# Will this change to a Trainium2 kernel pass its check?

The kernel runs 3 model parts in a row (olmo, olmoed, whisper) on the 8 cores of one Trainium2 chip. It is written with Tile and Bass and kept as a source tree under src/, which a build step joins into one file. The check builds it, runs it in the instruction-level simulator with the race detector on, and compares the outputs with a reference. The source before the change passes.

## The change

~~~diff
--- a/src/olmo/stages.py
+++ b/src/olmo/stages.py
@@ -53,7 +53,7 @@
         query_or_key(k, k.bank(b, [P, CW], F32, f"k{i}"), "k", i)
     project(k, k.vps[0], "w_v", 0, range(0, 4))
     sent = send_statistics(k, 6)
-    k.stream(k.gu_loads[:5], behind=sent, depth=DEPTH)
+    k.stream(k.gu_loads[:4], behind=sent, depth=DEPTH)
     project(k, k.vps[0], "w_v", 0, range(4, KT))
     k.nc.scalar.copy(k.v[0][:], k.vps[0][:])
 def attention(k):
@@ -102,7 +102,7 @@
     o_project(k, 0, (4, 5))
     keep_warm(k, 3, 6)
     o_project(k, 1, (4, 5))
-    k.stream(k.gu_loads[5:] + k.down_loads, behind=k.ex.gate("y0"), depth=DEPTH)
+    k.stream(k.gu_loads[4:] + k.down_loads, behind=k.ex.gate("y0"), depth=DEPTH)
     x_part(k, 1, (6, 7, 4, 5))
     keep_warm_in(k, 14, k.x2ps[1, 0][:])
 def hidden(k):
--- a/src/olmoed/loads.py
+++ b/src/olmoed/loads.py
@@ -38,7 +38,7 @@
         n = 4 if x < XT - 1 else 2
         for i in range(0, 4, n):
             t = k.tile(f"wd{x}_{i}", [128, n, DT], area=area, at=at + i)
-            loads.append(Load((t, src[:, i : i + n]), piece=2048))
+            loads.append(Load((t, src[:, i : i + n])))
             for j in range(n):
                 k.wd[x, i + j] = t[:, j]
     return loads
--- a/src/olmoed/stages.py
+++ b/src/olmoed/stages.py
@@ -58,5 +58,4 @@
     gate_up_half(k, 1, wait=WAIT_UP)
     hidden(k)
     exchange_hidden(k)
-    keep_warm(k, 46, "warm")
 
--- a/src/schedule.py
+++ b/src/schedule.py
@@ -1,6 +1,7 @@
 from src.common.handover import add_halves, store, store_slots, sums_to_all, sums_to_rank0
 from src.common.isa import P
 from src.common.order import follow
+from src.common.products import keep_warm
 from src.olmo import plan as olmo_plan
 from src.olmo import stages as olmo_stages
 from src.olmo.config import D
@@ -29,12 +30,12 @@
         olmo_stages.output_projection(olmo)
         olmoed_constants(olmoed)
         heads = olmoed_loads.attention_loads(olmoed)
-        olmoed.stream([olmoed_loads.small_load(olmoed), *heads[:4]])
+        olmoed.stream([olmoed_loads.small_load(olmoed), *heads[:5]])
         olmo_stages.hidden(olmo)
         sent = olmo_stages.first_sums(olmo)
-        olmoed.stream(heads[4:5], behind=sent)
+        olmoed.stream(heads[5:6], behind=sent)
         sent = olmo_stages.first_rows(olmo, olmoed.x)
-        olmoed.stream(heads[5:] + olmoed_loads.expert_loads(olmoed), behind=sent)
+        olmoed.stream(heads[6:] + olmoed_loads.expert_loads(olmoed), behind=sent)
         olmoed_plan.receive(olmoed, olmo)
         olmoed_stages.prepare(olmoed)
         olmoed_stages.attention(olmoed)
@@ -52,6 +53,7 @@
     return sums
 def run_olmoed(olmo, olmoed, whisper, sums):
     overflow(olmoed)
+    keep_warm(olmoed, 40, "warm")
     with olmoed.ex.phase(olmoed_plan.SUMS, sums):
         vector_tiles(whisper)
         whisper.stream(whisper_loads.first_loads(whisper))
--- a/src/whisper/cross_kv.py
+++ b/src/whisper/cross_kv.py
@@ -7,8 +7,8 @@
 class CrossKV:
     def __init__(self, k):
         self.k, self.fill, self.n, self.keys_done, self.tiles = k, k.fill, 0, False, 0
-        self.memT = k.tile("memT", [128, KT, KEYS], area="later")
-        self.KTp = k.tile("KTp", [128, 3, KEYS], area="later")
+        self.memT = k.tile("memT", [128, KT, KEYS], area="later", at=44)
+        self.KTp = k.tile("KTp", [128, 3, KEYS], area="later", at=59)
         k.nc.gpsimd.memset(self.KTp[0:64, 2, :], 0.0)
         unit = {"T": self.mem_tiles, "K": self.keys, "H": self.last_head_keys, "V": self.values}
         for what in PLAN["kv_order"].split():
--- a/src/whisper/loads.py
+++ b/src/whisper/loads.py
@@ -16,22 +16,19 @@
     return [(t, out, src[lo:hi, :, :]) for out, lo, hi in cuts]
 def first_loads(k):
     k.maps("mem_raw")
-    return [Load(*gb_parts(k, "a"), *row_parts(k, "b_k", "b_v", "b_q", "b_o"))]
+    small = Load(*gb_parts(k, "a"), *row_parts(k, "b_k", "b_v", "b_q", "b_o"), *vbias_parts(k))
+    piece = PLAN["piece"]
+    return [small, audio(k, (0, 1), piece), audio(k, (2, 3), piece), weight(k, "w_ck", piece), audio(k, (4, 5), piece)]
 def input_loads(k):
     return [
         weight(k, "w_k"),
         weight(k, "w_v"),
         weight(k, "w_q"),
-        Load(*gb_parts(k, "cm"), *row_parts(k, "b_cq", "b_co", "b_down"), *vbias_parts(k)),
-        weight(k, "w_ck"),
-        audio(k, (0,)),
-        audio(k, (1,)),
-        audio(k, (2,)),
+        Load(*gb_parts(k, "cm"), *row_parts(k, "b_cq", "b_co", "b_down")),
         Load(*out_parts(k, "w_o")),
-        audio(k, (3, 4), piece=PLAN["piece"]),
     ]
 def query_loads(k):
-    return [audio(k, (5,), piece=PLAN["piece"]), weight(k, "w_cq", piece=PLAN["piece"])]
+    return [weight(k, "w_cq", piece=PLAN["piece"])]
 def value_loads(k):
     t, src = k.tile("w_up", [128, KT, HID], area="later"), by_partition(k.ins["w_up"])
     up = [(t, t[:, i:i + 2, :], src[:, i:i + 2, :]) for i in range(0, KT, 2)]
--- a/src/whisper/plan.py
+++ b/src/whisper/plan.py
@@ -29,8 +29,8 @@
     sets=("mix", "x1", "maxima", "outputs", "mixA", "mixB", "x2", "down0", "down1", "rows"),
 )
 PLAN = {
-    "warm0": 33, "warm_a": 3, "qkvw": 4, "e3w": 14, "e4w": 17, "e5w": 2, "ln_m": 4,
-    "e1": 10, "e2": 21, "ln_c": 3, "cq": 2, "per_pair": 2,
+    "warm0": 6, "warm_a": 3, "qkvw": 4, "e3w": 14, "e4w": 17, "e5w": 2, "ln_m": 4,
+    "e0": 22, "e1": 4, "e2": 6, "ln_c": 3, "cq": 2, "per_pair": 2,
     "rescale_at": 5,
     "piece": 1280,
     "kv_order": "T00 T01 T10 T11 T20 T21 K00 T30 K01 T31 K02 K03 T40 K04 T41 K05 K06 T50 K07 T51 K08 K09 "
--- a/src/whisper/stages.py
+++ b/src/whisper/stages.py
@@ -27,13 +27,15 @@
 def start(k):
     k.fill = Fill()
     k.gb_a = gain_bias_evac(k, "a", gain_bias_rows(k, "a", "k0"))[0]
+    k.kv = CrossKV(k)
+    k.fill.emit(PLAN["e0"])
+    k.fill.flush()
     keep_warm(k, PLAN["warm0"], "S1")
 def first_norm(k):
     hT = ln_input(k)
     copy_x_own(k)
     return hT
 def self_attention_half(k, hT):
-    k.kv = CrossKV(k)
     keep_warm(k, PLAN["warm_a"], "S1")
     qkv = project_qkv(k, hT)
     keep_warm(k, PLAN["qkvw"], "S1", 256)
~~~

## Review

The change moves loads, the building of the CrossKV tiles and a keep_warm to other places in the order. To begin: how does src/schedule.py order the three kernels, and where is each Whisper stage called relative to the OLMoE phase?

~~~text
$ cat -n src/schedule.py | sed -n '1,80p'
1	from src.common.handover import add_halves, store, store_slots, sums_to_all, sums_to_rank0
2	from src.common.isa import P
3	from src.common.order import follow
4	from src.olmo import plan as olmo_plan
5	from src.olmo import stages as olmo_stages
6	from src.olmo.config import D
7	from src.olmoed import loads as olmoed_loads
8	from src.olmoed import plan as olmoed_plan
9	from src.olmoed import stages as olmoed_stages
10	from src.olmoed.constants import constants as olmoed_constants
11	from src.olmoed.down import down
12	from src.olmoed.overflow import overflow
13	from src.whisper import loads as whisper_loads
14	from src.whisper import plan as whisper_plan
15	from src.whisper import stages as whisper_stages
16	from src.whisper.config import T as TEXT
17	from src.whisper.masks import fills_on_pool, masks_on_pool
18	from src.whisper.vectors import vector_tiles
19	def run(olmo, olmoed, whisper):
20	    olmoed.tile("x", [P, D], area="x")
21	    sums = run_olmo(olmo, olmoed, whisper)
22	    run_olmoed(olmo, olmoed, whisper, sums)
23	    run_whisper(olmo, olmoed, whisper)
24	def run_olmo(olmo, olmoed, whisper):
25	    with olmo.ex.phase(olmo_plan.PHASE, [*olmo_plan.PHASE.tiles(olmo), olmoed.x]):
26	        olmo_stages.start(olmo)
27	        olmo_stages.queries_keys_values(olmo)
28	        olmo_stages.attention(olmo)
29	        olmo_stages.output_projection(olmo)
30	        olmoed_constants(olmoed)
31	        heads = olmoed_loads.attention_loads(olmoed)
32	        olmoed.stream([olmoed_loads.small_load(olmoed), *heads[:4]])
33	        olmo_stages.hidden(olmo)
34	        sent = olmo_stages.first_sums(olmo)
35	        olmoed.stream(heads[4:5], behind=sent)
36	        sent = olmo_stages.first_rows(olmo, olmoed.x)
37	        olmoed.stream(heads[5:] + olmoed_loads.expert_loads(olmoed), behind=sent)
38	        olmoed_plan.receive(olmoed, olmo)
39	        olmoed_stages.prepare(olmoed)
40	        olmoed_stages.attention(olmoed)
41	        olmoed_stages.partial_rows(olmoed)
42	        olmoed_stages.routing(olmoed)
43	        olmoed.stream(olmoed_loads.late_expert_loads(olmoed))
44	        olmoed_stages.finished_rows(olmoed)
45	        olmo_stages.last_rows(olmo)
46	        olmoed.stream(olmoed_loads.down_loads(olmoed, range(5)))
47	        masks_on_pool(whisper)
48	        sums = olmoed_plan.SUMS.tiles(olmoed)
49	        olmoed.nc.gpsimd.memset(olmoed.halves[TEXT:, 1:], 0.0)
50	        olmoed_stages.experts(olmoed)
51	        whisper_stages.prepare(whisper)
52	    return sums
53	def run_olmoed(olmo, olmoed, whisper, sums):
54	    overflow(olmoed)
55	    with olmoed.ex.phase(olmoed_plan.SUMS, sums):
56	        vector_tiles(whisper)
57	        whisper.stream(whisper_loads.first_loads(whisper))
58	        down(olmoed)
59	        sums_to_all(olmoed, olmoed.y, olmoed.halves, TEXT)
60	        fills_on_pool(whisper)
61	        sent = olmoed.ex.let_go(olmoed.y[0:1, 0:1])
62	        whisper.stream(whisper_loads.input_loads(whisper), behind=sent)
63	        whisper_stages.start(whisper)
64	        whisper.tile("x", [P, D], area="x")
65	        add_halves(olmoed, olmoed.halves, whisper.x, range(3), slice(0, TEXT))
66	        sums_to_rank0(olmoed, olmoed.y, olmoed.halves, TEXT)
67	def run_whisper(olmo, olmoed, whisper):
68	    with whisper.ex.phase(whisper_plan.PHASE, whisper_stages.receive_buffers(whisper)):
69	        hT = whisper_stages.first_norm(whisper)
70	        add_halves(olmoed, olmoed.halves, whisper.x, (3,), slice(0, TEXT))
71	        add_halves(olmoed, olmoed.halves, whisper.x, range(4), slice(TEXT, P))
72	        whisper_stages.self_attention_half(whisper, hT)
73	        whisper_stages.cross_attention_half(whisper)
74	        whisper_stages.last_norm(whisper)
75	        stores = [
76	            store(olmo, olmo.out[0:P, :], olmoed.x[:], whisper.nc.sync),
77	            store_slots(olmo, olmo.out[P:, :], olmo.out_all, whisper.nc.sync),
78	            store(olmoed, olmoed.out[:, :], whisper.x[:], whisper.nc.sync),
79	        ]
80	        follow(whisper.tc, stores[0].ins, whisper.gates["ln_m"], "stores behind an exchange")
~~~

Which source files exist in src/, so that the tile allocator and the Whisper stages can be found?

~~~text
$ wc -l src/*
     1 src/NAME
   206 src/build.py
    54 src/common/arena.py
    33 src/common/constants.py
    88 src/common/exchange.py
    16 src/common/handover.py
    20 src/common/isa.py
    12 src/common/norms.py
    43 src/common/order.py
    27 src/common/place.py
    37 src/common/products.py
    35 src/common/program.py
    28 src/common/rope.py
    27 src/common/route.py
    14 src/common/softmax.py
    42 src/common/stream.py
    24 src/main.py
    53 src/olmo/attention.py
    19 src/olmo/config.py
    28 src/olmo/constants.py
    61 src/olmo/ffn.py
    19 src/olmo/final.py
    41 src/olmo/loads.py
    51 src/olmo/oproj.py
    39 src/olmo/plan.py
    34 src/olmo/qkv.py
   149 src/olmo/stages.py
    61 src/olmoed/attention.py
    24 src/olmoed/config.py
    36 src/olmoed/constants.py
    57 src/olmoed/down.py
    60 src/olmoed/experts.py
    58 src/olmoed/loads.py
    15 src/olmoed/outproj.py
    69 src/olmoed/overflow.py
    42 src/olmoed/plan.py
    16 src/olmoed/qkv.py
    44 src/olmoed/routing.py
    61 src/olmoed/stages.py
    82 src/schedule.py
    19 src/whisper/config.py
   122 src/whisper/cross_attn.py
    76 src/whisper/cross_kv.py
    62 src/whisper/layernorm.py
    41 src/whisper/loads.py
    31 src/whisper/masks.py
    41 src/whisper/mlp.py
    40 src/whisper/plan.py
    84 src/whisper/self_attn.py
    56 src/whisper/stages.py
    41 src/whisper/vectors.py
  2439 total
~~~

schedule.py lines 55 to 66 show first_loads streamed before down and whisper_stages.start inside the SUMS phase. How does arena.py place a tile with area and at, and does it check overlap with live tiles?

~~~text
$ cat -n src/common/arena.py | sed -n '1,54p'
1	from itertools import combinations, cycle
2	from typing import NamedTuple
3	from concourse import mybir
4	from src.common.isa import BF, F32, PSUM
5	KIB = 1024
6	ZONES = {"low": (0, 64), "mid": (64, 32), "high": (96, 32), "turn": (128, 32), "const": (160, 8), "rest": (168, 39.75)}
7	BANK_BYTES = 2048
8	class Span(NamedTuple):
9	    zone: str
10	    lo: float = 0
11	    size: float | None = None
12	    over: tuple = ()
13	    def range(self):
14	        start, whole = ZONES[self.zone]
15	        first = int((start + self.lo) * KIB)
16	        return first, first + int((whole - self.lo if self.size is None else self.size) * KIB)
17	def check_areas(layer, spans):
18	    for m, n in combinations(spans, 2):
19	        (a, b), (c, d) = spans[m].range(), spans[n].range()
20	        assert b <= c or d <= a or m in spans[n].over or n in spans[m].over, f"{layer}: areas {m} and {n} share bytes"
21	class Area:
22	    def __init__(self, pool, name, span):
23	        self.pool, self.name, self.places = pool, name, {}
24	        self.lo, self.hi = span.range()
25	        self.next = self.lo
26	    def tile(self, name, shape, dtype=BF, at=None):
27	        size = mybir.dt.size(dtype)
28	        for n in shape[1:]:
29	            size *= n
30	        size = -(-size // 32) * 32
31	        if at is not None:
32	            offset = self.lo + int(at * KIB)
33	        else:
34	            offset, room = self.places.setdefault(name, (self.next, size))
35	            assert size <= room, f"{name}: the first tile of this name was smaller"
36	            self.next = max(self.next, offset + room)
37	        assert self.lo <= offset and offset + size <= self.hi, f"{name}: area {self.name} is {offset + size - self.hi} bytes too small"
38	        return self.pool.tile(shape, dtype, name=name, tag=f"{name}_{offset}", offset=offset)
39	class Arena:
40	    def __init__(self, tc, stack):
41	        self.sbuf = stack.enter_context(tc.tile_pool(name="arena", bufs=1))
42	        self.psum = stack.enter_context(tc.tile_pool(name="banks", bufs=1, space=PSUM))
43	    def areas(self, layer, spans):
44	        check_areas(layer, spans)
45	        return {name: Area(self.sbuf, f"{layer}.{name}", span) for name, span in spans.items()}
46	    def bank(self, i, shape, dtype=F32, name="ps"):
47	        return self.psum.tile(shape, dtype, name=f"{name}_b{i}", tag=f"{name}_b{i}", offset=BANK_BYTES * i)
48	class Banks:
49	    def __init__(self, arena, names, turn):
50	        self.arena, self.names, self.turn = arena, names, cycle(turn)
51	    def tile(self, at, shape, dtype=F32, name="ps"):
52	        return self.arena.bank(self.names.get(at, at), shape, dtype, name)
53	    def next(self, shape, dtype=F32):
54	        return self.arena.bank(next(self.turn), shape, dtype)
~~~

The CrossKV work moves earlier. Which PSUM banks, inputs and engines do the units of CrossKV use in cross_kv.py?

~~~text
$ cat -n src/whisper/cross_kv.py | sed -n '1,76p'
1	from src.common.isa import AF, BF
2	from src.common.order import apart
3	from src.common.products import contract, copies, transposes
4	from src.whisper.config import GH, KEYS, KT
5	from src.whisper.plan import PLAN
6	from src.whisper.vectors import vbias_columns
7	class CrossKV:
8	    def __init__(self, k):
9	        self.k, self.fill, self.n, self.keys_done, self.tiles = k, k.fill, 0, False, 0
10	        self.memT = k.tile("memT", [128, KT, KEYS], area="later")
11	        self.KTp = k.tile("KTp", [128, 3, KEYS], area="later")
12	        k.nc.gpsimd.memset(self.KTp[0:64, 2, :], 0.0)
13	        unit = {"T": self.mem_tiles, "K": self.keys, "H": self.last_head_keys, "V": self.values}
14	        for what in PLAN["kv_order"].split():
15	            self.fill.add(unit[what[0]], int(what[1]), int(what[2:] or 0))
16	    def need_keys(self):
17	        while not self.keys_done:
18	            self.fill.emit(1)
19	        self.fill.flush()
20	    def need_values(self, t):
21	        while self.tiles <= t:
22	            self.fill.emit(1)
23	        if self.tiles == t + 1:
24	            self.fill.flush()
25	    def frames(self, half):
26	        return slice(384 * half, 384 * half + 384)
27	    def mem_tiles(self, t, half):
28	        k = self.k
29	        at = f"k{(2 * t + half) % 3}" if t < 3 else f"S{t % 2}{'ab'[half]}"
30	        ps = k.bank(at, [128, 5, 128], BF, "memT_ps")
31	        transposes(k, ps, [k.mem_raw[t][:, 5 * half + i::KT] for i in range(5)])
32	        self.fill.flush()
33	        [copy] = copies(k, "DA"[half])
34	        self.fill.later(copy, self.memT[:, 5 * half:5 * half + 5, 128 * t:128 * t + 128], ps[:])
35	    def keys(self, half, i):
36	        k, nc, frames = self.k, self.k.nc, self.frames(half)
37	        if i == 0:
38	            self.fill.flush()
39	            self.kp = [k.bank((("k0", "k1"), ("k2", "t0"))[half][p], name="k_ps") for p in range(2)]
40	        for p, ps in enumerate(self.kp):
41	            weight = k.w_ck[:, i, 128 * p:128 * p + 128]
42	            nc.tensor.matmul(ps[:, 0:384], weight, self.memT[:, i, frames], start=(i == 0), stop=(i == KT - 1))
43	        if i == KT - 1:
44	            if half == 0:
45	                vbias_columns(k, "t0")
46	            for p, ps in enumerate(self.kp):
47	                self.fill.later(nc.scalar.activation, self.KTp[:, p, frames], ps[:, 0:384], AF.Identity, bias=k.vb[:, p:p + 1])
48	    def last_head_keys(self, first, _):
49	        k, nc = self.k, self.k.nc
50	        if first == 0:
51	            self.k4 = k.bank("k0", name="k4_ps")
52	        for i in (first, first + 1):
53	            for half in range(2):
54	                out, frames = self.k4[64 * half:64 * half + 64, 0:384], self.memT[:, i, self.frames(half)]
55	                nc.tensor.matmul(out, k.w_ck[:, i, 256:320], frames, start=(i == 0), stop=(i == KT - 1))
56	        if first == KT - 2:
57	            self.keys_done = True
58	            for half in range(2):
59	                rows = slice(64 * half, 64 * half + 64)
60	                dst = self.KTp[64:128, 2, self.frames(half)]
61	                self.fill.later(nc.scalar.activation, dst, self.k4[rows, 0:384], AF.Identity, bias=k.vb[rows, 2:3])
62	    def values(self, t, part):
63	        k = self.k
64	        if part == 0:
65	            self.fill.flush()
66	            self.n += 1
67	            self.vp = k.bank(f"k{self.n % 2}", name="v_ps")
68	        ps, steps = self.vp, range(5 * part, 5 * part + 5)
69	        contract(k, ps[:, 0:320], lambda i: self.memT[:, i, 128 * t:128 * t + 128], lambda i: k.w_cv[:, i, :], steps, part == 0, part == 1)
70	        if part == 1:
71	            self.tiles += 1
72	            [copy] = copies(k, PLAN["v_evac"][t])
73	            self.fill.later(self.store_values, copy, t, ps)
74	    def store_values(self, copy, t, ps):
75	        evac = copy(self.k.Vaug[:, t, :, 0:64], ps[:, 0:320].rearrange("p (h d) -> p h d", h=GH))
76	        apart(self.k, evac, self.k.ones_fill[t], "values and ones are alternating columns, which Tile takes as one span")
~~~

The change edits whisper/stages.py at start. Which Whisper stages come in which order, and where are the fill units emitted now?

~~~text
$ cat -n src/whisper/stages.py | sed -n '1,56p'
1	from src.common.order import Fill
2	from src.common.place import Side
3	from src.common.products import keep_warm
4	from src.whisper.config import HALF, T
5	from src.whisper.cross_attn import cross_attention, cross_maxima, cross_output, cross_queries
6	from src.whisper.cross_kv import CrossKV
7	from src.whisper.layernorm import ln_gathered, ln_input
8	from src.whisper.loads import down_loads, query_loads, value_loads
9	from src.whisper.masks import build_perm, copy_x_own, finish_masks
10	from src.whisper.mlp import mlp
11	from src.whisper.plan import PHASE, PLAN
12	from src.whisper.self_attn import project_qkv, self_attention, self_output
13	from src.whisper.vectors import gain_bias_evac, gain_bias_rows
14	def receive_buffers(k):
15	    shared = PHASE.tiles(k)
16	    for t, n in ((k.recs_f, 3), (k.recmA, 1), (k.recmB, 2)):
17	        k.nc.gpsimd.memset(t[:, 8 * n * HALF:], 0.0)
18	    k.recs = k.recs_f[:, 0:24 * HALF].rearrange("p (r c) -> p r c", r=8)
19	    k.recd = (k.recd0[:], k.recd1[:])
20	    k.nc.gpsimd.memset(k.recf[:, 1:], 0.0)
21	    return shared
22	def prepare(k):
23	    k.maps("gates")
24	    k.side = Side(k, "const")
25	    build_perm(k)
26	    finish_masks(k)
27	def start(k):
28	    k.fill = Fill()
29	    k.gb_a = gain_bias_evac(k, "a", gain_bias_rows(k, "a", "k0"))[0]
30	    keep_warm(k, PLAN["warm0"], "S1")
31	def first_norm(k):
32	    hT = ln_input(k)
33	    copy_x_own(k)
34	    return hT
35	def self_attention_half(k, hT):
36	    k.kv = CrossKV(k)
37	    keep_warm(k, PLAN["warm_a"], "S1")
38	    qkv = project_qkv(k, hT)
39	    keep_warm(k, PLAN["qkvw"], "S1", 256)
40	    self_attention(k, *qkv)
41	    k.stream(query_loads(k), behind=k.gates["mix"])
42	    k.fill.emit(PLAN["e1"])
43	    self_output(k)
44	    k.fill.emit(PLAN["e2"])
45	def cross_attention_half(k):
46	    hT = ln_gathered(k, k.rec1, k.gb_c, k.perm[:], "c")
47	    k.stream(value_loads(k), behind=k.gates["ln_c"])
48	    cross_queries(k, hT)
49	    diag = cross_maxima(k)
50	    k.stream(down_loads(k), behind=k.gates["maxima"])
51	    cross_attention(k, diag)
52	    cross_output(k)
53	def last_norm(k):
54	    k.hT_m = ln_gathered(k, k.rec2, k.gb_m, k.c.ident[0:T, 0:T], "m")
55	def last_product(k):
56	    mlp(k, k.hT_m)
~~~

The new offsets 44 and 59 and the plan keys are set against a table. What does whisper/plan.py hold for areas, kv_order and the banks?

~~~text
$ cat -n src/whisper/plan.py | sed -n '1,40p'
1	from src.common.arena import Span
2	from src.common.exchange import Phase
3	from src.common.isa import F32
4	from src.whisper.config import COLS, GH, HALF, PAD, T
5	AREAS = {
6	    "early": Span("mid", 0, 64),
7	    "later": Span("low"),
8	    "act": Span("turn", 12),
9	    "act_m": Span("turn", 0, 8),
10	    "x": Span("turn", 8, 4),
11	    "const": Span("rest", 4, 4),
12	    "act_c": Span("rest", 8, 14),
13	    "recv": Span("rest", 23.75),
14	}
15	EARLY = ("w_k", "w_v", "w_q", "w_ck", "w_cq", "w_o")
16	BANK = {"k0": 0, "k1": 1, "k2": 2, "t0": 3, "S0": 4, "S0a": 4, "S0b": 5, "S1": 6, "S1a": 6, "S1b": 7}
17	PHASE = Phase(
18	    "recv",
19	    {
20	        **{name: ([128, n * (8 * HALF + PAD)],) for name, n in (("recs_f", 3), ("recmA", 1), ("recmB", 2))},
21	        "rec1": ([T, 8, 86], F32),
22	        "mrec": ([T, GH], F32),
23	        "orec": ([128, GH, HALF],),
24	        "rec2": ([T, 8, 86], F32),
25	        "recd0": ([T, 8, COLS // 2],),
26	        "recd1": ([T, 8, COLS // 2],),
27	        "recf": ([T, 8, COLS],),
28	    },
29	    sets=("mix", "x1", "maxima", "outputs", "mixA", "mixB", "x2", "down0", "down1", "rows"),
30	)
31	PLAN = {
32	    "warm0": 33, "warm_a": 3, "qkvw": 4, "e3w": 14, "e4w": 17, "e5w": 2, "ln_m": 4,
33	    "e1": 10, "e2": 21, "ln_c": 3, "cq": 2, "per_pair": 2,
34	    "rescale_at": 5,
35	    "piece": 1280,
36	    "kv_order": "T00 T01 T10 T11 T20 T21 K00 T30 K01 T31 K02 K03 T40 K04 T41 K05 K06 T50 K07 T51 K08 K09 "
37	                "K10 K11 K12 K13 K14 K15 K16 K17 K18 K19 H0 H2 H4 H6 H8 "
38	                "V00 V01 V10 V11 V20 V21 V30 V31 V40 V41 V50 V51",
39	    "v_evac": "AAADDD",
40	}
~~~

stages.py shows CrossKV built in self_attention_half at line 36 before the change. In vectors.py, which tiles, banks and sequences do vector_tiles, gain_bias_rows, vbias_parts and vbias_columns use?

~~~text
$ cat -n src/whisper/vectors.py | sed -n '1,41p'
1	from src.common.isa import BF, F32
2	from src.common.products import row_on_all, transposes
3	from src.common.stream import as_row
4	from src.whisper.config import COLS, D, KT
5	ROWS = {"b_k": 320, "b_q": 320, "b_v": 320, "b_o": COLS, "b_co": COLS, "b_down": COLS, "b_cq": 320}
6	def vector_tiles(k):
7	    k.gb_rows = {t: k.tile("gb_" + t, [2 * len(t), D], area="early") for t in ("a", "cm")}
8	    k.row = {n: k.tile("row_" + n, [1, w], area="early") for n, w in ROWS.items()}
9	    k.nc.vector.memset(k.tile("vbias", [20, 128], area="early")[:], 0.0)
10	def gb_parts(k, t):
11	    names = [p + c for c in t for p in ("g_", "b_")]
12	    return [(k.gb_rows[t], k.gb_rows[t][i:i + 1, :], as_row(k.ins[n])) for i, n in enumerate(names)]
13	def row_parts(k, *names):
14	    return [(k.row[n], as_row(k.ins[n])) for n in names]
15	def vbias_parts(k):
16	    t, ck = k.vbias, k.ins["b_ck"]
17	    parts = [(t, t[0:2, :], ck[0:256].rearrange("(k p) -> k p", p=128))]
18	    for half in range(2):
19	        parts.append((t, t[2:3, 64 * half:64 * half + 64], ck[256:320].rearrange("(o n) -> o n", o=1)))
20	    parts.append((t, t[3:8, :], k.ins["b_up"][:].rearrange("(k p) -> k p", p=128)))
21	    src = k.ins["b_cv"][:].rearrange("(g c) -> g c", g=4)
22	    for b in range(3):
23	        w = 128 if b < 2 else 64
24	        parts.append((t, t[8 + 4 * b:12 + 4 * b, 0:w], src[:, 128 * b:128 * b + w]))
25	    return parts
26	def gain_bias_rows(k, t, at):
27	    n = 2 * len(t)
28	    ps = k.bank(at, [128, KT, n], BF, "gbT_" + t)
29	    transposes(k, ps, [k.gb_rows[t][:, i::KT] for i in range(KT)], k.c.ident[0:n, 0:n])
30	    return ps
31	def gain_bias_evac(k, t, ps):
32	    gb = k.tile("gbf_" + t, [128, 2 * len(t), KT], F32, "const")
33	    k.nc.vector.tensor_copy(gb[:], ps[:].rearrange("p k i -> p i k"))
34	    return [(gb[:, 2 * i, :], gb[:, 2 * i + 1, :]) for i in range(len(t))]
35	def vbias_columns(k, at):
36	    ps = k.bank(at, [128, 20], BF, "vbT")
37	    k.nc.tensor.transpose(ps[:], k.vbias[:], k.c.ident[0:20, 0:20])
38	    k.nc.vector.tensor_copy(k.tile("vb", [128, 8], F32, "const")[:], ps[:, 0:8])
39	    k.nc.vector.tensor_copy(k.tile("bcv", [128, 12], area="const")[:], ps[:, 8:20])
40	def open_with_bias(k, ps, name):
41	    row_on_all(k, ps, k.row[name][:, 0:ps.free_size()], stop=False)
~~~

Which areas, banks and phases does src/olmoed/plan.py define, whose bytes the new Whisper tiles may share?

~~~text
$ cat -n src/olmoed/plan.py | sed -n '1,42p'
1	from src.common.arena import Span
2	from src.common.exchange import Phase
3	from src.common.isa import CORES
4	from src.olmo.plan import flat
5	from src.olmoed.config import DT, F, T, TEAM
6	AREAS = {
7	    "low": Span("low"),
8	    "mid": Span("mid"),
9	    "attn": Span("high"),
10	    "high": Span("high", over=("attn",)),
11	    "const": Span("const", 5.75, 2.25),
12	    "early": Span("mid", 0, 16, over=("mid",)),
13	    "xT": Span("turn", 0, 4),
14	    "junk": Span("turn", 12, 4),
15	    "rows": Span("turn", 20, 4),
16	    "hidden": Span("turn", 0, 8, over=("xT",)),
17	    "over_a": Span("mid", 0, 20, over=("mid", "early")),
18	    "over_c": Span("mid", 20, 8, over=("mid",)),
19	    "tail": Span("turn", 8, 4),
20	    "turn": Span("turn", 12, over=("junk", "rows")),
21	    "x": Span("rest", 0, 4),
22	    "slots": Span("rest", 22.5, 3.5),
23	    "out": Span("rest", 26, 4),
24	    "over_b": Span("rest", 26, 12.75, over=("out",)),
25	    "late": Span("rest", 26, 12.75, over=("out", "over_b")),
26	    "cols": Span("rest", 38.75, 1),
27	}
28	GATE_UP_AT = {
29	    ("w_gate", 0): [("low", 8 * e) for e in range(4)],
30	    ("w_up", 0): [("low", 32 + 8 * e) for e in range(4)],
31	    ("w_gate", 1): (("mid", 16), ("mid", 24), ("high", 0), ("high", 8)),
32	    ("w_up", 1): (("high", 16), ("high", 24), ("mid", 0), ("mid", 8)),
33	}
34	DOWN_AT = [("turn", 4 * x) for x in range(5)] + [("low", 4 * x) for x in range(11)]
35	TURN = (0, 1, 2, 3, 4)
36	BANK = {"warm": 5, "sums0": 6, "sums1": 7}
37	def receive(k, before):
38	    k.st_every = before.ssq_all[0 : 2 * CORES]
39	    k.parts, k.x2, k.x2_tile = flat(before.y_all1), flat(before.y_all0), before.y_all0
40	    k.hid_all = k.parts.rearrange("p (r f) -> p r f", r=TEAM)
41	OVERFLOW = Phase("over_c", {"over_every": ([128, CORES, F],)}, sets=("over",))
42	SUMS = Phase("hidden", {"halves": ([T, CORES, DT],)}, sets=("y", "y_rest"))
~~~

cross_kv.py uses fill.add, emit, later and flush. What does Fill in order.py do when emit is called before the other stages?

~~~text
$ cat -n src/common/order.py | sed -n '1,43p'
1	from concourse import mybir
2	class Pipeline:
3	    def __init__(self, k, name, *hops):
4	        self.sems = {h: k.tc.alloc_semaphore(f"{name}_{h}") for h in hops}
5	        self.count, self.done = dict.fromkeys(hops, 0), {}
6	        self.section = k.tc.tile_critical(name=name, done=self.done)
7	    def __enter__(self):
8	        self.section.__enter__()
9	        return self
10	    def __exit__(self, *error):
11	        for hop, n in self.count.items():
12	            self.done.setdefault((self.sems[hop], n), [])
13	        return self.section.__exit__(*error)
14	    def signal(self, hop, instruction, tiles=()):
15	        instruction.then_inc(self.sems[hop], 1)
16	        self.count[hop] += 1
17	        if tiles:
18	            self.done[self.sems[hop], self.count[hop]] = list(tiles)
19	    def wait(self, engine, hop, count=None):
20	        engine.wait_ge(self.sems[hop], self.count[hop] if count is None else count)
21	class Fill:
22	    def __init__(self):
23	        self.units, self.late = [], []
24	    def add(self, fn, *args):
25	        self.units.append((fn, args))
26	    def emit(self, n):
27	        for _ in range(min(n, len(self.units))):
28	            fn, args = self.units.pop(0)
29	            fn(*args)
30	    def drain(self):
31	        self.emit(len(self.units))
32	        self.flush()
33	    def later(self, fn, *args, **how):
34	        self.late.append((fn, args, how))
35	    def flush(self):
36	        while self.late:
37	            fn, args, how = self.late.pop(0)
38	            fn(*args, **how)
39	def follow(tc, later, earlier, why):
40	    sync = mybir.DependencyInfo(mybir.DependencyClass.Sync, mybir.DependencyReason.DATA)
41	    tc.add_manual_dep(later, earlier.ins.name, sync, reason=why)
42	def apart(k, a, b, why):
43	    k.tc.declare_no_dep(a.ins, b.ins, reason=why)
~~~

cross_kv.py lines 39 to 42 keep banks k2 and t0 open over K10 to K19. Under the new counts K10 to K13 come before self_output; which banks do project_qkv, self_attention and self_output take?

~~~text
$ cat -n src/whisper/self_attn.py | sed -n '1,80p'
1	from src.common.exchange import GATHER
2	from src.common.isa import ALU, F32, bcast_lead, bcast_mid
3	from src.common.products import contract
4	from src.common.softmax import exponents, inverse_ln, row_max
5	from src.whisper.config import COLS, GH, HALF, KT, PAIR_AT, T
6	from src.whisper.layernorm import residual_payload, split_residual
7	from src.whisper.vectors import gain_bias_evac, gain_bias_rows, open_with_bias
8	def project_qkv(k, hTs):
9	    nc, (flat, hT) = k.nc, hTs
10	    k_ps, v_ps = k.bank("S0a", name="k_s_ps"), k.bank("S0b", name="v_s_ps")
11	    pk = k_ps[:, 0:3 * T].rearrange("p (a t) -> p a t", a=3)
12	    q_ps = k.bank("t0", name="q_s_ps")
13	    pq = q_ps[:, 0:3 * HALF].rearrange("p (a t) -> p a t", a=3)
14	    def proj(ps, n, w, t):
15	        for p, at in enumerate(PAIR_AT):
16	            nc.tensor.matmul(ps[:, p, :], k.row[n][:, at:at + 128], k.c.ones[0:1, 0:t], start=True, stop=False)
17	            contract(k, ps[:, p, :], lambda i: w[:, i, at:at + 128], lambda i: hT[:, i, 0:t], range(KT), first=False)
18	    kT = k.tile("kT", [128, 3, T], area="act")
19	    v = k.tile("v", [T, GH + 1, 64], area="act")
20	    nc.gpsimd.memset(v[:, GH, :], 0.0)
21	    proj(pk, "b_k", k.w_k, T)
22	    nc.scalar.copy(kT[:], pk[:])
23	    open_with_bias(k, v_ps[:, 0:320], "b_v")
24	    contract(k, v_ps[:, 0:320], lambda i: flat[:, T * i:T * i + 128], lambda i: k.w_v[:, i, :], range(KT), first=False)
25	    nc.scalar.copy(v[:, 0:GH, :], v_ps[0:T, 0:320].rearrange("t (h d) -> t h d", h=GH))
26	    proj(pq, "b_q", k.w_q, HALF)
27	    nc.vector.tensor_scalar(k.QBs[64:128, :, 1, :], pq[64:128, :, :], 0.125, None, ALU.mult)
28	    nc.scalar.mul(k.QBs[0:64, 0:2, 0, :], pq[0:64, 0:2, :], 0.125)
29	    return kT, v
30	def diagonals(k, ident, x, name):
31	    n = x.shape[0]
32	    d = k.tile(name, [n, GH, n], area="act")
33	    k.nc.vector.tensor_tensor(d[:], bcast_lead(ident, GH), bcast_mid(x[:], n), ALU.mult)
34	    return d
35	def head_at(h):
36	    return (h // 2, h % 2) if h < 4 else (2, 1)
37	def self_attention(k, kT, v):
38	    nc, QB, ident, ones = k.nc, k.QBs, k.c.ident, k.c.ones
39	    s_ps, t_ps = k.bank("S1a", name="sa_ps"), k.bank("S1b", name="st_s_ps")
40	    s5 = s_ps[0:HALF, 0:GH * T].rearrange("q (h k) -> q h k", h=GH)
41	    nc.tensor.matmul(s5[:], ident[0:HALF, 0:HALF], bcast_lead(k.maskq[:], GH), start=True, stop=False)
42	    for h in range(GH):
43	        p, s = head_at(h)
44	        nc.tensor.matmul(s5[:, h, :], QB[:, p, s, :], kT[:, p, :], start=False, stop=(h == GH - 1))
45	    gb = gain_bias_rows(k, "cm", "k1")
46	    nm = k.tile("nm_s", [HALF, GH], F32, "const")
47	    row_max(k, nm[:], s5[:])
48	    diag = diagonals(k, ident[0:HALF, 0:HALF], nm, "diag_s")
49	    k.gb_c, k.gb_m = gain_bias_evac(k, "cm", gb)
50	    tq = GH * HALF
51	    t5 = t_ps[0:T, 0:tq]
52	    nc.tensor.matmul(t5.rearrange("k (h q) -> k h q", h=GH), ident[0:T, 0:T], bcast_lead(k.maskk[:], GH), start=True, stop=False)
53	    for p in range(3):
54	        q = QB[:, p, p // 2:, :].rearrange("d s t -> d (s t)")
55	        nc.tensor.matmul(t5[:, 2 * HALF * p:min(2 * HALF * (p + 1), tq)], kT[:, p, :], q, start=False, stop=False)
56	    nc.tensor.matmul(t5, ones[0:HALF, 0:T], diag[:].rearrange("q h t -> q (h t)"), start=False, stop=True)
57	    pT = k.tile("pT_s", [T, GH, HALF], area="act")
58	    exponents(k, pT[:], t5.rearrange("k (h q) -> k h q", h=GH))
59	    O, L = k.bank("S0a", [128, 3, HALF], name="o_s_ps"), k.bank("S0b", [128, 3, HALF], name="l_s_ps")
60	    def per_head(dst, src):
61	        for h in range(GH):
62	            lo, n = 64 * (h % 2), (1 if h < 4 else 2)
63	            nc.tensor.matmul(dst[lo:lo + 64 * n, h // 2, :], src(h, n), pT[:, h, :], start=True, stop=True)
64	    rl = k.tile("rl_s", [128, 3, HALF], F32, "act")
65	    per_head(L, lambda h, n: ones[0:T, 0:64 * n])
66	    inverse = inverse_ln(k, rl[:], L[:])
67	    next(inverse)
68	    per_head(O, lambda h, n: v[:, h:h + n, :].rearrange("t h d -> t (h d)"))
69	    next(inverse)
70	    k.gates["mix"] = nc.vector.tensor_tensor(k.mix[:].rearrange("p t b -> p b t"), O[:], rl[:], ALU.mult)
71	    k.ex.swap(k.recs, k.mix[:].rearrange("p t b -> p (t b)"), "mix", repeat=GATHER)
72	def self_output(k):
73	    nc = k.nc
74	    yps = k.bank("t0", name="y1_ps")
75	    y, at = yps[:, 0:COLS], [(g, b) for g in range(4) for b in range(3)]
76	    open_with_bias(k, y, "b_o")
77	    nc.tensor.matmul(y, k.c.ident[0:T, :], k.x_own[:], start=False, stop=False)
78	    mixT = lambda i: k.recs_f[:, 288 * at[i][0] + at[i][1]:288 * at[i][0] + at[i][1] + 3 * 127 + 1:3]
79	    contract(k, y, mixT, lambda i: k.w_o[:, *at[i], :], range(len(at)), first=False)
80	    pay = residual_payload(k, yps[0:T, 0:COLS], "1")
~~~

self_attn.py line 74 takes t0 (bank 3) in self_output. The new counts reach K09 at unit 22, then e1=4 emits K10 to K13, which open k_ps on t0; e2 continues it with K14. The library's rule for a replaced tile was not read; it stays likely. The open accumulation on t0 weighs most. Does the check on the changed kernel end in a cycle of waits?

## Verdict

1. The change emits CrossKV units in start: e0=22, then e1=4 before self_output and e2=6 after it.
2. In kv_order, K09 is unit 22, so e0 ends there. The four units of e1 are K10 to K13; K14 follows in e2.
3. K10 allocates k_ps on k2 and t0 (cross_kv.py line 39). Both tiles accumulate to K19. t0 is bank 3 (plan.py line 16).
4. self_output allocates y1_ps on t0 (self_attn.py line 74). Before the change e1=10 ended at T31, with k_ps open on k0 and k1; K10 came after self_output. Now y1_ps takes bank 3 between K13 and K14. Its slot needs the last use of k_ps, which includes K14 to K19 and the KTp activation, all emitted later and likely kept behind y1_ps on the tensor engine: a cycle.
5. SBUF: memT lies at 44 to 59 KiB of zone low, KTp from 59. The OLMoE down tiles end at 44 (DOWN_AT), so these are apart from them. Other overlays of zone mid, such as over_c at 20 to 28, rest on Tile's tracking, which was not read: open.
6. vbias: K09 reads it, and its load now stands in first_loads: closed.
7. The OLMo split and the earlier head load were not closed and weigh less. Step 4 decides: deadlock.

Forecast: deadlock.

## The check

~~~text
tile_stack_olmo_olmoed_whisper.py: 49 modules, 2283 lines
E   concourse.bass_interp.DeadlockException: Deadlock detected!
E   Tile y1_ps_b3_3696 (needed by I-3697, InstMatmult from src/common/products.py:25) is waiting for a slot of tag 'y1_ps_b3' (without tag= or offset=, a tile's tag is its name) of pool 'banks' (bufs=1); live tiles on the bytes of that tag's free slots: k_ps_b3_3687.
E   If tiles on the same bytes must be live at the same time, give one of them other bytes, for example with offset= or a larger ring window.
Core 0 deadlocked waiting for tile slot y1_ps_b3_3696 (space=PSUM, bytes=262144, tag=Some("y1_ps_b3_banks_98")) in I-3697
(cores stuck: [0]; every core's waits and its program are in check.log)
1 failed
~~~

## Finding the cause

The message names y1_ps on bank 3 waiting for k_ps_b3_3687, as step 4 predicted. Which banks do layernorm.py and its payload helpers take, so that k1 can be judged as a free bank for half 1?

~~~text
$ grep -rnE 'bank|fill|keep_warm|def |"(k|t|S)[0-9]' src/whisper/layernorm.py
3:from src.common.products import keep_warm, transposes
8:def rstd_of(k, mv, tag):
12:def transpose_h(k, h, gb, perm, tag):
18:    for (_, ks), at in zip(EVAC, ("S0a", "S1a", "S0b", "S1b")):
19:        ps = k.bank(at, [128, len(ks), T], BF, f"tr_{tag}{at}")
23:        k.fill.emit(PLAN["ln_c"])
25:        keep_warm(k, PLAN["ln_m"], "t0")
33:def ln_input(k):
43:def residual_payload(k, ps, tag):
49:def split_residual(k, x, tag):
54:def ln_gathered(k, rec, gb, perm, tag):
~~~

cross_attn.py line 26 calls need_keys. In what order are banks taken and fill units emitted there, up to the values?

~~~text
$ cat -n src/whisper/cross_attn.py | sed -n '8,87p'
8	from src.whisper.self_attn import diagonals
9	from src.whisper.vectors import open_with_bias
10	def cross_queries(k, hTs):
11	    nc, QB, hT = k.nc, k.QB, hTs[1]
12	    qps = k.bank("S0a", name="q_ps")
13	    for p, at in enumerate(PAIR_AT):
14	        bias = k.row["b_cq"][:, at:at + 128]
15	        nc.tensor.matmul(qps[:, T * p:T * p + T], bias, k.c.ones[0:1, 0:T], start=(p == 0), stop=False, skip_group_check=True)
16	    for n, i in enumerate(READY):
17	        for p, at in enumerate(PAIR_AT):
18	            weight, out = k.w_cq[:, i, at:at + 128], qps[:, T * p:T * p + T]
19	            nc.tensor.matmul(out, weight, hT[:, i, :], start=False, stop=(n == KT - 1), skip_group_check=True)
20	    k.fill.emit(PLAN["cq"])
21	    q3 = qps[:, 0:3 * T].rearrange("p (a t) -> p a t", a=3)
22	    nc.scalar.mul(QB[64:128, :, 1, :], q3[64:128, :, :], 0.125)
23	    nc.vector.tensor_scalar(QB[0:64, 0:2, 0, :], q3[0:64, 0:2, :], 0.125, None, ALU.mult)
24	def cross_maxima(k):
25	    nc, KTp = k.nc, k.kv.KTp
26	    k.kv.need_keys()
27	    mloc = k.tile("mloc", [T, GH], F32, "act")
28	    for p in range(3):
29	        heads = (0, 1) if p < 2 else (1,)
30	        S = {s: k.bank(f"S{s}", [128, 2, 512], name="sc_ps") for s in heads}
31	        for n in range(2):
32	            for s in heads:
33	                at, rows = T * (2 * p + s), slice(64 * s, 64 * s + 64)
34	                nc.tensor.matmul(S[s][:, n, 0:384], k.QBf[rows, at:at + 128], KTp[rows, p, 384 * n:384 * n + 384], start=True, stop=True)
35	        for s in heads:
36	            h = min(2 * p + s, GH - 1)
37	            row_max(k, mloc[:, h:h + 1], S[s][0:T, :, 0:384], AX.XY, negate=False)
38	        k.fill.emit(PLAN["per_pair"])
39	    swapped = [(k.mrec[0:HALF, :], mloc[HALF:T, :]), (k.mrec[HALF:T, :], mloc[0:HALF, :])]
40	    k.ex.to_pair(swapped, "maxima", [k.mrec[:]])
41	    k.tile("mb", [T, GH], area="const")
42	    k.gates["maxima"] = nc.vector.tensor_copy(k.mb[:], mloc[:])
43	    return diagonals(k, k.nident[:], k.mb, "diag_c")
44	def rescale(k):
45	    v = k.nc.vector
46	    theirs, top, a = k.tile("mb_r", [T, GH], area="const"), k.tile("top", [T, GH], F32, "const"), k.tile("a", [T, GH], F32, "const")
47	    v.tensor_copy(theirs[:], k.mrec[:])
48	    v.tensor_tensor(top[:], k.mb[:], theirs[:], ALU.max)
49	    v.tensor_tensor(top[:], k.mb[:], top[:], ALU.subtract)
50	    exponents(k, a[:], top[:])
51	    d = diagonals(k, k.c.ident[0:T, 0:T], a, "diag_a")
52	    ps = k.bank("t0", name="a_ps")
53	    k.nc.tensor.matmul(ps[:, 0:480], k.c.ones[0:T, :], d[:].rearrange("q h t -> q (h t)"), start=True, stop=True)
54	    A = k.tile("A", [128, GH, T], F32, "act_c")
55	    k.nc.scalar.copy(A[:], ps[:, 0:480].rearrange("p (h t) -> p h t", h=GH))
56	    return A
57	def weigh_frames(k, diag):
58	    nc, QB, KTp = k.nc, k.QB, k.kv.KTp
59	    pT = k.tile("pT_c", [128, NKT, GH * T], area="act_c")
60	    ol = k.bank("k2", name="ol_ps")
61	    dg = diag[:].rearrange("q h t -> q (h t)")
62	    def scores(t):
63	        st = k.bank(("S0a", "S0b", "S1a", "S1b")[t % 4], name="st_ps")
64	        nc.tensor.matmul(st[:, 0:480], k.c.ones[0:T, :], dg, start=True, stop=False)
65	        for p in range(3):
66	            cols, q = slice(2 * T * p, min(2 * T * (p + 1), 5 * T)), QB[:, p, p // 2:, :].rearrange("d s t -> d (s t)")
67	            nc.tensor.matmul(st[:, cols], KTp[:, p, 128 * t:128 * t + 128], q, start=False, stop=(p == 2))
68	        exponents(k, pT[:, t, :], st[:, 0:480])
69	    def weighted(t):
70	        k.kv.need_values(t)
71	        for h in range(GH):
72	            nc.tensor.matmul(ol[:, T * h:T * h + T], k.Vaug[:, t, h, :], pT[:, t, T * h:T * h + T],
73	                             start=(t == 0 and h == 0), stop=(t == NKT - 1 and h == GH - 1), skip_group_check=True)
74	    for t in range(NKT):
75	        scores(t)
76	        k.fill.emit(1)
77	        if t >= 2:
78	            weighted(t - 2)
79	        if t == PLAN["rescale_at"]:
80	            A = rescale(k)
81	    weighted(NKT - 2)
82	    weighted(NKT - 1)
83	    return ol[:, 0:480].rearrange("p (h t) -> p h t", h=GH), A
84	def cross_attention(k, diag):
85	    v = k.nc.vector
86	    o5, A = weigh_frames(k, diag)
87	    k.fill.drain()
~~~

layernorm.py uses S0a, S1a, S0b and S1b, emits ln_c at line 23 and warms t0 at line 25. Under which tags do the two branches run, and does the fill of ln_c run for the first norm after start?

~~~text
$ cat -n src/whisper/layernorm.py | sed -n '8,62p'
8	def rstd_of(k, mv, tag):
9	    rstd = k.tile("rstd_" + tag, [T, 1], F32, "const")
10	    inv_rms(k, rstd[:], mv[:, 1:2], EPS)
11	    return rstd
12	def transpose_h(k, h, gb, perm, tag):
13	    nc, (gain, bias) = k.nc, gb
14	    flat = k.tile("hT_" + tag, [128, KT * T + PAD], area="act_m" if tag == "m" else "act")
15	    nc.gpsimd.memset(flat[:, KT * T:], 0.0)
16	    hT = flat[:, 0:KT * T].rearrange("p (k t) -> p k t", k=KT)
17	    views = []
18	    for (_, ks), at in zip(EVAC, ("S0a", "S1a", "S0b", "S1b")):
19	        ps = k.bank(at, [128, len(ks), T], BF, f"tr_{tag}{at}")
20	        views.append(ps)
21	        transposes(k, ps, [h[:, i::KT] for i in ks], perm)
22	    if tag == "c":
23	        k.fill.emit(PLAN["ln_c"])
24	    if tag == "m":
25	        keep_warm(k, PLAN["ln_m"], "t0")
26	    for (eng, ks), ps in zip(EVAC, views):
27	        for n, i in enumerate(ks):
28	            if eng == "D":
29	                nc.vector.tensor_scalar(hT[:, i, :], ps[:, n, :], gain[:, i:i + 1], bias[:, i:i + 1], ALU.mult, ALU.add)
30	            else:
31	                nc.scalar.activation(hT[:, i, :], ps[:, n, :], AF.Identity, bias=bias[:, i:i + 1], scale=gain[:, i:i + 1])
32	    return flat, hT
33	def ln_input(k):
34	    v, x = k.nc.vector, k.x[0:T, 0:D]
35	    st, mv = k.tile("st_a", [T, 4, 6], F32, "const"), k.tile("mv_a", [T, 2], F32, "const")
36	    for i in range(4):
37	        v.bn_stats(st[:, i, :], x[:, 320 * i:320 * (i + 1)])
38	    v.bn_aggr(mv[:], st[:])
39	    rstd = rstd_of(k, mv, "a")
40	    h = k.tile("h_a", [T, D], area="act")
41	    v.tensor_scalar(h[:], x, mv[:, 0:1], rstd[:], ALU.subtract, ALU.mult)
42	    return transpose_h(k, h, k.gb_a, k.perm[:], "a")
43	def residual_payload(k, ps, tag):
44	    pay = k.tile("pay_" + tag, [T, 86], F32, "act_m")
45	    pb = pay[:].bitcast(BF)[:, 0:COLS]
46	    k.nc.vector.tensor_copy(pb, ps)
47	    k.nc.vector.bn_stats(pay[:, 80:86], pb)
48	    return pay
49	def split_residual(k, x, tag):
50	    xb, rest = k.tile("xb_" + tag, [T, COLS], area="act_m"), k.tile("xr_" + tag, [T, COLS], F32, "act_m")
51	    k.nc.gpsimd.tensor_copy(xb[:], x[:])
52	    k.nc.gpsimd.tensor_tensor(rest[:], x[:], xb[:], ALU.subtract)
53	    return xb, rest
54	def ln_gathered(k, rec, gb, perm, tag):
55	    v = k.nc.vector
56	    mv = k.tile("mv_" + tag, [T, 2], F32, "const")
57	    k.gates["ln_" + tag] = v.bn_aggr(mv[:], rec[:, :, 80:86])
58	    rstd = rstd_of(k, mv, tag)
59	    x = rec[:].bitcast(BF)[:, :, 0:COLS]
60	    h = k.tile("h_" + tag, [T, D], area="act_m" if tag == "m" else "act")
61	    v.tensor_scalar(h[:].rearrange("t (r c) -> t r c", r=8), x, mv[:, 0:1], rstd[:], ALU.subtract, ALU.mult)
62	    return transpose_h(k, h, gb, perm, tag)
~~~

cross_attn.py was read from line 8 to 87; its line 60 takes k2 and line 52 takes t0. Which lines of src/ take k1 by that name or through an f-string, and could meet a half-1 accumulation moved there?

~~~text
$ grep -rnE '"k1"|f"k\{' src
src/whisper/cross_kv.py:29:        at = f"k{(2 * t + half) % 3}" if t < 3 else f"S{t % 2}{'ab'[half]}"
src/whisper/cross_kv.py:39:            self.kp = [k.bank((("k0", "k1"), ("k2", "t0"))[half][p], name="k_ps") for p in range(2)]
src/whisper/cross_kv.py:67:            self.vp = k.bank(f"k{self.n % 2}", name="v_ps")
src/whisper/mlp.py:19:    U = [k.bank(at, name="up_ps") for at in ("k0", "k1", "k2", "t0")]
src/whisper/plan.py:16:BANK = {"k0": 0, "k1": 1, "k2": 2, "t0": 3, "S0": 4, "S0a": 4, "S0b": 5, "S1": 6, "S1a": 6, "S1b": 7}
src/whisper/self_attn.py:45:    gb = gain_bias_rows(k, "cm", "k1")
src/olmo/stages.py:53:        query_or_key(k, k.bank(b, [P, CW], F32, f"k{i}"), "k", i)
~~~

layernorm.py lines 18 to 25 take S banks, run ln_c under tag c and warm t0 under tag m. The k1 search gave cross_kv.py, mlp.py line 19 and self_attn.py line 45, whose copy precedes K10. Does k1 for half 1 cure the slot wait?

The message names y1_ps (bank 3) waiting for a slot while k_ps_b3 is live. The new PLAN value e0=22 makes start emit every unit from T00 through K09, so e1=4 emits K10 to K13 before self_output. K10 allocates k_ps on k2 and t0 (cross_kv.py line 39) and keeps both open to K19. self_output then takes t0 for y1_ps (self_attn.py line 74), while e2=6 emits K14 to K19 only afterwards and the evacuation comes later still. y1_ps therefore waits for uses that stand behind it. Before the change e1=10 ended at T31, so K10 came after self_output. The half-1 products can take k1, which gain_bias_rows has released by then and self_output does not use.

~~~diff
--- a/src/whisper/cross_kv.py
+++ b/src/whisper/cross_kv.py
@@ -36,7 +36,7 @@
         k, nc, frames = self.k, self.k.nc, self.frames(half)
         if i == 0:
             self.fill.flush()
-            self.kp = [k.bank((("k0", "k1"), ("k2", "t0"))[half][p], name="k_ps") for p in range(2)]
+            self.kp = [k.bank((("k0", "k1"), ("k2", "k1"))[half][p], name="k_ps") for p in range(2)]
         for p, ps in enumerate(self.kp):
             weight = k.w_ck[:, i, 128 * p:128 * p + 128]
             nc.tensor.matmul(ps[:, 0:384], weight, self.memT[:, i, frames], start=(i == 0), stop=(i == KT - 1))
~~~

The build should get past y1_ps, because k1 is free from K10 to K19 and values flushes before taking k1 again. The kernel likely passes; lane waits and the earlier loads over zone mid were not closed and remain the risk.

~~~text
tile_stack_olmo_olmoed_whisper.py: 49 modules, 2283 lines
Relative error of output 0 in the simulator: 4.606e-03
Relative error of output 1 in the simulator: 5.827e-03
Relative error of output 2 in the simulator: 6.940e-03
1 passed
~~~

## Why

The changed src/whisper/plan.py sets e0 to 22, so start emits the units T00 to K09, and e1=4 emits K10 to K13 before self_output. K10 takes k_ps tiles on k2 and t0, which stay in use up to K19 and its evacuation. self_output takes t0, bank 3, for y1_ps, while K14 to K19 are emitted after it. The build stopped in Tile's scheduler: y1_ps_b3 waited for a slot with k_ps_b3_3687 live. With k1 in place of t0 for half 1 in src/whisper/cross_kv.py, and nothing else altered, the check passed.

In these runs the build failed where y1_ps was taken on t0 amid the half-1 accumulation on t0, and the check passed where that accumulation began after self_output or used k1 instead of t0.

Read before the verdict: src/schedule.py:1-80, src/common/arena.py:1-54, src/whisper/cross_kv.py:1-76, src/whisper/stages.py:1-56, src/whisper/plan.py:1-40, src/whisper/vectors.py:1-41, src/olmoed/plan.py:1-42, src/common/order.py:1-43, src/whisper/self_attn.py:1-80.
